# Will this change to a Trainium2 kernel pass its check?

The kernel runs 3 model parts in a row (wan, longf, mobilellm) on the 8 cores of one Trainium2 chip. It is written with Tile and Bass and kept as a source tree under src/, which a build step joins into one file. The check builds it, runs it in the instruction-level simulator with the race detector on, and compares the outputs with a reference. The source before the change passes.

## The change

~~~diff
--- a/src/common/exchange.py
+++ b/src/common/exchange.py
@@ -71,12 +71,13 @@
             engine.clobber_nop([engine.lower_ap(d if _is_ap(d) else d[:]) for d in t.dsts])
             engine.nop().then_inc(here, 1)
         t.dsts = []
-    def retire(self, name, engine):
-        t = self.open.pop(name)
-        gone = self.local(f"gone_{engine.engine.name}")
-        with self.tc.tile_critical(done={(gone, 1): t.srcs}):
-            engine.wait_ge(t.line.sent, t.leave)
-            engine.clobber_nop([engine.lower_ap(s if _is_ap(s) else s[:]) for s in t.srcs])
+    def retire(self, engine, *names):
+        ts = [self.open.pop(name) for name in names]
+        srcs, gone = [s for t in ts for s in t.srcs], self.local(f"gone_{engine.engine.name}")
+        with self.tc.tile_critical(done={(gone, 1): srcs}):
+            for t in ts:
+                engine.wait_ge(t.line.sent, t.leave)
+            engine.clobber_nop([engine.lower_ap(s if _is_ap(s) else s[:]) for s in srcs])
             engine.nop().then_inc(gone, 1)
     def swap(self, name, dst, src, line=None):
         return self.post(name, lambda r: [Send(r ^ 1, dst[:], src[:])], [dst], [src], line=line)
--- /dev/null
+++ b/src/common/pipeline.py
@@ -0,0 +1,12 @@
+def filled_and_kept(ctx, name, units, reads, writes):
+    nc, n = ctx.nc, len(units)
+    filled, kept = ctx.net.local(name + "_filled"), ctx.net.local(name + "_kept")
+    banks = [bank for bank, _, _, _ in units]
+    with ctx.tc.tile_critical(done={(filled, n): reads["pe"], (kept, n): [*banks, *reads["act"], *writes]}):
+        for u, (_, out, pairs, keep) in enumerate(units):
+            for i, (lhsT, rhs) in enumerate(pairs):
+                last = nc.tensor.matmul(out, lhsT, rhs, start=i == 0, stop=i == len(pairs) - 1)
+            last.then_inc(filled, 1)
+            nc.scalar.wait_ge(filled, u + 1)
+            keep().then_inc(kept, 1)
+
--- a/src/common/residual.py
+++ b/src/common/residual.py
@@ -8,7 +8,6 @@
         part, recv, t = sent[c]
         net.land(t, ctx.nc.vector)
         add(c, part, recv)
-        net.retire(f"{name}.{c}", ctx.nc.vector)
     for c in range(chunks + 1 + lag):
         ps = product(c) if c < chunks else None
         if late is not None:
@@ -16,5 +15,7 @@
         late = ps
         if c > lag:
             join(c - lag - 1)
+        if c == chunks + lag:
+            net.retire(ctx.nc.vector, *(f"{name}.{i}" for i in range(chunks)))
         yield
 
--- a/src/longf/layer.py
+++ b/src/longf/layer.py
@@ -25,8 +25,7 @@
     up = [sublayer.up(ctx, x1[t], hid[t]) for t in range(2)]
     play((look, 7), (out[0], 1), (look, 1), (out[0], 1), (look, 3), (out[0], 1), (look, 1), (out[0], 1), (look, 1), (out[0], 1), (out[1], 1),
          (out[0], 2), (out[1], 1), (out[0], 1))
-    for name in ("l_in", "l_k", "l_v"):
-        net.retire(name, nc.tensor)
+    net.retire(nc.tensor, "l_in", "l_k", "l_v")
     play((out[0], None))
     z2 = [sublayer.start_sum(ctx, x1[0][:], "b_down")]
     play((up[0], 1), (out[1], 1), (up[0], 1), (out[1], 2), (up[0], 1), (out[1], 1))
--- a/src/longf/sublayer.py
+++ b/src/longf/sublayer.py
@@ -23,7 +23,7 @@
     net.land(t, nc.vector)
     nc.vector.tensor_add(zb[:], z[:], recv[:])
     nc.gpsimd.tensor_add(z[:], z[:], recv[:])
-    net.retire(name, nc.vector)
+    net.retire(nc.vector, name)
     yield
     yield from centered(ctx, SUM, z, zb, a.next("l_mean"), a.next("l_rstd"), D, EPS)
     nc.vector.tensor_mul(zb[:], zb[:], wide(vec.col(gain, 0, KT), TILE))
--- a/src/mobilellm/layer.py
+++ b/src/mobilellm/layer.py
@@ -32,10 +32,9 @@
     ctx.m_rows_sent, ctx.m_holds = [], []
     drain(qkv.project(ctx, h))
     net.land(ctx.m_sent, nc.tensor)
-    for name in ("m_in", "m_rows"):
-        net.retire(name, nc.tensor)
+    net.retire(nc.tensor, "m_in", "m_rows")
     drain(attention.attend(ctx, [a["m_kv"], *ctx.m_kv_in]))
-    net.retire("m_kv", nc.tensor)
+    net.retire(nc.tensor, "m_kv")
     net.land(rows_sent, nc.vector)
     out = sublayer.attention_out(ctx, a["m_mix"])
     play((out, 4))
--- a/src/schedule.py
+++ b/src/schedule.py
@@ -25,10 +25,11 @@
     stages = wan_plan.STAGES + longf_plan.STAGES + mobilellm_plan.STAGES
     arena = Arena(sbuf, [*ring_bufs(stages, "w_cross"), *consts.bufs(stages), *wan_plan.bufs(), *longf_plan.bufs(stages[0]), *mobilellm_plan.bufs(stages[0])], stages)
     ctx = Ctx(nc, tc, ins, outs, arena, Banks(psum))
-    ctx.net, ctx.rank, ctx.tables = Net(tc), nc.partition_id(), Tables(nc)
-    ctx.stream = Stream(tc, arena, wan_plan.loads(ins, ctx.rank) + longf_plan.loads(ins) + mobilellm_plan.loads(ins), "w_up.4")
+    ctx.net, ctx.tables = Net(tc), Tables(nc)
     holds = [nc.dram_tensor(f"y{i}_hold", shape, BF16) for i, shape in enumerate(([1024, 1536], [640, 768]))]
     with tc.manual_schedule():
+        ctx.rank = nc.partition_id()
+        ctx.stream = Stream(tc, arena, wan_plan.loads(ins, ctx.rank) + longf_plan.loads(ins) + mobilellm_plan.loads(ins), "w_up.4")
         ctx.consts = consts.Consts(ctx)
         handed = []
         rest = wan.run(ctx, lambda c: (longf_qkv.halo_buffers(c), mobilellm.clear_first(c)), lambda: (longf_start.fetches(ctx), mobilellm_start.fetches(ctx)),
@@ -45,6 +46,5 @@
                 store(ctx, outs[i][:, :], holds[i][:, :])
         mobilellm.run(ctx, h, rows, stores)
         mobilellm.store_rows(ctx)
-    for name in list(ctx.net.open):
-        ctx.net.retire(name, nc.sync)
+    ctx.net.retire(nc.sync, *list(ctx.net.open))
 
--- a/src/wan/ffn.py
+++ b/src/wan/ffn.py
@@ -1,4 +1,5 @@
-from src.common.matmul import accumulate, parts
+from src.common.matmul import accumulate
+from src.common.pipeline import filled_and_kept
 from src.common.norms import column_sums, rsqrt
 from src.common.residual import share_and_add
 from src.common.tables import GELU
@@ -32,22 +33,18 @@
         for k in range(4 * c, 4 * c + 4):
             nc.vector.tensor_scalar(cen[:, k, :], cen[:, k, :], a["mod_plus"][:, 1, k:k + 1], mod(ctx, 3, k), op0=ALU.mult, op1=ALU.add)
         yield
-def up(ctx, tiles, t=None):
+def up(ctx, t):
     nc, vec, hid, h = ctx.nc, ctx.vecs["wan"], ctx.arena["hid"], ctx.arena["h2T"]
-    for m in tiles:
-        n = min(384, FF_OWN - 384 * (m // 3))
-        w = ctx.stream.get(f"w_up.{m // 3}", shape=(12, n))
-        at, size = 128 * (m % 3), min(128, FF_OWN - 128 * m)
-        if t is None:
-            ps = ctx.banks.take(ACC, (128, T), F32)
-            out, dst = parts(ps[:size], 2), hid[:size, m, :]
-            accumulate(nc, out, [(w[:, k, at:at + size], h[:, :, k, :]) for k in range(KT)])
-        else:
-            ps = ctx.banks.take(ACC, (128, 128), F32)
-            dst = hid[:size, m, 128 * t:128 * t + 128]
-            accumulate(nc, ps[:size], [(w[:, k, at:at + size], h[:, t, k, :]) for k in range(KT)])
+    for c in range(6):
+        n, units = min(384, FF_OWN - 384 * c), []
+        w = ctx.stream.get(f"w_up.{c}", shape=(12, n))
+        for m in range(3 * c, 3 * c + 3):
+            at, size, bank = 128 * (m % 3), min(128, FF_OWN - 128 * m), ctx.banks.take((4, 5, 6), (128, 128), F32)
+            keep = lambda m=m, size=size, bank=bank: nc.scalar.activation(
+                hid[:size, m, 128 * t:128 * t + 128], bank[:size], ACT.Gelu_apprx_tanh, bias=vec.col("b_up", m)[:size])
+            units.append((bank, bank[:size], [(w[:, k, at:at + size], h[:, t, k, :]) for k in range(KT)], keep))
         ctx.tables.use(GELU)
-        nc.scalar.activation(dst, ps[:size], ACT.Gelu_apprx_tanh, bias=vec.col("b_up", m)[:size])
+        filled_and_kept(ctx, "up", units, dict(pe=[ctx.stream.slots[f"w_up.{c}"], h], act=[vec.cols]), [hid])
         yield
 def halve(ctx, t, xb):
     ctx.nc.scalar.mul(ctx.arena["x2h"][:, t], xb[:], 0.5)
--- a/src/wan/layer.py
+++ b/src/wan/layer.py
@@ -77,7 +77,7 @@
     mod.biases(ctx)
     yield
     yield from source.finish(ctx, ctx.source_sent)
-    ctx.net.retire("source", ctx.nc.vector)
+    ctx.net.retire(ctx.nc.vector, "source")
     yield
 def run(ctx, clear_first, fetch_more, prepare, half_done):
     a, net, nc = ctx.arena, ctx.net, ctx.nc
@@ -103,8 +103,7 @@
         net.land(t, nc.tensor)
     play((look, 1), (pieces, 1), (look, 1), (pieces, 1), (look, 1), (pieces, 1), (look, 3), (pieces, 1), (look, 1), (pieces, None), (out[0], 1), (look, 1), (out[0], 1), (look, 1), (out[0], 1), (look, 1), (out[0], 1), (look, 1),
          (out[0], 1), (look, 1), (out[0], 1), (look, None), (out[0], 1), (query[0], 1))
-    for name in ("k_near", "k_far", "k_hop", "v_near", "v_far", "v_hop"):
-        net.retire(name, nc.tensor)
+    net.retire(nc.tensor, "k_near", "k_far", "k_hop", "v_near", "v_far", "v_hop")
     mix2, xb2 = [a.next("mixT") for _ in range(2)], [a.next("x2") for _ in range(2)]
     seek = [cross.attend(ctx, t, cq[t], stat[t], stat_in[t], rc[t], mix2[t]) for t in range(2)]
     out2 = [reduce.attention_out(ctx, t, "w_co", mix2[t], xb2[t], "in_co", res=xb[t], bias_row=2) for t in range(2)]
@@ -115,10 +114,10 @@
          (seek[1], 3), (out2[0], 1), (seek[1], 1), (out2[0], 1), (seek[1], 1), (out2[0], 1), (norm[0], 1), (seek[1], 1), (norm[0], 1),
          (seek[1], None), (out2[1], 1), (norm[0], 2), (out2[1], 1), (norm[0], 1), (out2[1], 1), (norm[0], 1), (out2[1], 1),
          (norm[0], 1))
-    up = [ffn.up(ctx, range(18), t) for t in range(2)]
-    play((up[0], 3), (out2[1], 1), (up[0], 1), (out2[1], 1), (up[0], 1), (out2[1], 1), (norm[1], 1), (up[0], 1), (norm[1], 1),
-         (ffn.halve(ctx, 0, xb2[0]), None), (up[0], 1), (norm[1], 1), (up[0], 1), (norm[1], None), (up[0], None), (ffn.halve(ctx, 1, xb2[1]), None), (prepare, 1),
-         (up[1], 3), (prepare, 1), (up[1], 3), (prepare, None), (up[1], None))
+    up = [ffn.up(ctx, t) for t in range(2)]
+    play((up[0], 1), (out2[1], 2), (up[0], 1), (out2[1], 1), (norm[1], 1), (up[0], 1), (norm[1], 2), (ffn.halve(ctx, 0, xb2[0]), None),
+         (up[0], 1), (norm[1], 2), (up[0], 1), (norm[1], None), (up[0], None), (ffn.halve(ctx, 1, xb2[1]), None), (prepare, 1),
+         (up[1], 1), (prepare, 1), (up[1], 1), (prepare, None), (up[1], None))
     down = ffn.down(ctx, half_done)
     play((down, 6))
     return down
--- a/src/wan/mod.py
+++ b/src/wan/mod.py
@@ -41,7 +41,7 @@
     nc.vector.tensor_add(a["mods"][:, at:at + RANKS * n], ps[:], ctx.vecs["b_mod"].col("b_mod", at, RANKS * n))
     i = 0 if at == 0 else 1
     nc.vector.tensor_scalar(a["mod_plus"][:, i, :], mod(ctx, 3 * i + 1, 0, KT), 1.0, None, op0=ALU.add)
-    ctx.net.retire(f"mod{n}", nc.vector)
+    ctx.net.retire(nc.vector, f"mod{n}")
     yield
 def biases(ctx):
     nc, a, vec = ctx.nc, ctx.arena, ctx.vecs["wan"]
--- a/src/wan/plan.py
+++ b/src/wan/plan.py
@@ -22,7 +22,7 @@
         Buf("mem_rows", (128, 2, 1536), BF16, s, "w_mem"), Buf("memT", (128, KT, MEM), BF16, "w_q", "w_mem"),
         Buf("ck_part", (128, 2, MEM), BF16, "w_mem", "w_att"), Buf("cv_part", (128, 2, 192), BF16, "w_mem", "w_att"),
         Buf("ck_sq", (128, 2, MEM), BF16, "w_mem", "w_mem"), Buf("ck_sum", (1, MEM), F32, "w_mem", "w_att"), Buf("ck_sums", (8, MEM), F32, s, "w_att"),
-        Buf("x0h", (128, KT, 128), BF16, s, "w_cross", copies=2), Buf("x2h", (128, 2, KT, 128), BF16, "w_up", "w_down"),
+        Buf("x0h", (128, KT, 128), BF16, s, "w_cross", copies=2), Buf("x2h", (128, 2, KT, 128), BF16, "w_up", "l_in"),
         Buf("hT", (128, 2, KT, 128), BF16, "w_mod", "w_q"),
         Buf("cs_rows", (128, 2, 2, 64), BF16, s, "w_kv"), Buf("cs_twice", (128, 2, 2, 128), BF16, s, "w_kv"),
         Buf("cosT", (128, T), F32, s, "w_q"), Buf("sinT", (128, T), F32, s, "w_q"),
@@ -40,10 +40,10 @@
         Buf("st", (128, 8), F32, s, "w_down", copies=6),
         Buf("mixT", (128, 6, 128), BF16, "w_att", "w_up", copies=2),
         Buf("x1", (128, KT, 128), BF16, "w_att", "w_ln2", copies=2), Buf("x2", (128, KT, 128), BF16, "w_cross", "w_up", copies=2),
-        Buf("part", (128, 4, 128), BF16, "w_att", "w_down", copies=6),
+        Buf("part", (128, 4, 128), BF16, "w_att", "l_qkv", copies=6),
         Buf("in_o", (128, 4, 128), BF16, "w_q", "w_cross", copies=6),
         Buf("in_co", (128, 4, 128), BF16, "w_att", "w_up", copies=6),
-        Buf("in_down", (128, 4, 128), BF16, "w_ln2", "w_down", copies=6),
+        Buf("in_down", (128, 4, 128), BF16, "w_ln2", "l_qkv", copies=6),
         Buf("cqT", (128, 6, 128), BF16, "w_att", "w_ln2", copies=2), Buf("csq", (128, 6, 128), BF16, "w_att", "w_cross", copies=1),
         Buf("cstat", (128, 1), F32, s, "w_down", copies=2), Buf("cstat_in", (128, 1), F32, s, "w_down", copies=2),
         Buf("rc", (128, 1), F32, s, "w_down", copies=2),
--- a/src/wan/proj.py
+++ b/src/wan/proj.py
@@ -41,7 +41,7 @@
     nc, a = ctx.nc, ctx.arena
     ctx.net.land(t, nc.vector)
     nc.vector.tensor_add(out[:], a[stat][:], a[stat_in][:])
-    ctx.net.retire(name, nc.vector)
+    ctx.net.retire(nc.vector, name)
     rsqrt(ctx, out[:], out[:], D, EPS)
 def row_sums(ctx, ring, name, sq, stat, stat_in, tokens):
     nc = ctx.nc
@@ -54,7 +54,7 @@
     nc = ctx.nc
     ctx.net.land(t, nc.vector)
     nc.vector.tensor_add(out[:], stat[:], stat_in[:])
-    ctx.net.retire(name, nc.vector)
+    ctx.net.retire(nc.vector, name)
     rsqrt(ctx, out[:], out[:], D, EPS, factor=SCALE)
 def values(ctx, weight, src, out):
     nc = ctx.nc
~~~

## Review

The change adds filled_and_kept in src/common/pipeline.py and batches Net.retire. What do Net, its local semaphores and the critical sections in src/common/exchange.py look like before the change?

~~~text
$ cat -n src/common/exchange.py | sed -n '1,80p'
1	from dataclasses import dataclass, field
2	from concourse.replica_groups import get_cc_xor_peer_info
3	N_ARMS = 128
4	RANKS = 8
5	GROUPS = (2, 4, 6)
6	@dataclass
7	class Send:
8	    to: int
9	    out: object
10	    src: object
11	    engines: int = 16
12	    def count(self, rank):
13	        return min(self.engines, 16 if (self.to ^ rank) < 4 else 8)
14	@dataclass
15	class Line:
16	    recv: object
17	    sent: object
18	    arrived: int = 0
19	    left: int = 0
20	@dataclass
21	class Transfer:
22	    line: Line
23	    arrive: int
24	    leave: int
25	    dsts: list
26	    srcs: list
27	def _mask(full, n):
28	    bits = [b for b in range(16) if full >> b & 1][:n]
29	    return sum(1 << b for b in bits)
30	class Net:
31	    def __init__(self, tc):
32	        self.tc, self.nc, self.open, self.shared = tc, tc.nc, {}, {}
33	        self.lines, self.turn, self.pairs = 0, 0, [[], []]
34	    def _peer(self, arm, rank, to, n):
35	        p = get_cc_xor_peer_info(arm.logical, rank ^ to, node_id_4=arm.node_id_4)
36	        return dict(pid=p.peer_pid, routing_id=p.peer_routing_id, dma_engine_mask=_mask(p.peer_dma_mask, n))
37	    def local(self, name):
38	        if name not in self.shared:
39	            self.shared[name] = self.tc.alloc_semaphore("net_" + name)
40	        return self.shared[name]
41	    def line(self, name):
42	        self.lines += 1
43	        return Line(*(self.tc.alloc_semaphore(f"{name}{self.lines}_{end}", fresh=True) for end in ("recv", "sent")))
44	    def post(self, name, table, dsts, srcs, after=None, line=None):
45	        nc = self.nc
46	        sends = {r: table(r) for r in range(RANKS)}
47	        arrive = {r: sum(s.count(q) for q in sends for s in sends[q] if s.to == r) for r in range(RANKS)}
48	        leave = {r: sum(s.count(r) for s in sends[r]) for r in range(RANKS)}
49	        line = line or self.line(name)
50	        all_in, all_out = max(arrive.values()), max(leave.values())
51	        line.arrived, line.left = line.arrived + all_in, line.left + all_out
52	        t = Transfer(line, line.arrived, line.left, dsts, srcs)
53	        posted = self.local("posted")
54	        with self.tc.tile_critical(done={(posted, 1): srcs + dsts}):
55	            if after is not None:
56	                nc.gpsimd.wait_ge(after.line.recv, after.arrive)
57	            for arm in nc.gpsimd.switch_core_id(n=N_ARMS):
58	                r = arm.logical % RANKS
59	                for s in sends[r]:
60	                    nc.gpsimd.remote_dma(s.out, s.src, remote_sem=line.recv, local_sem=line.sent, **self._peer(arm, r, s.to, s.count(r)))
61	                for sem, short in ((line.recv, all_in - arrive[r]), (line.sent, all_out - leave[r])):
62	                    if short:
63	                        nc.gpsimd.sem_inc(sem, short)
64	            nc.gpsimd.nop().then_inc(posted, 1)
65	        self.open[name] = t
66	        return t
67	    def land(self, t, engine):
68	        here = self.local(f"here_{engine.engine.name}")
69	        with self.tc.tile_critical(done={(here, 1): t.dsts}):
70	            engine.wait_ge(t.line.recv, t.arrive)
71	            engine.clobber_nop([engine.lower_ap(d if _is_ap(d) else d[:]) for d in t.dsts])
72	            engine.nop().then_inc(here, 1)
73	        t.dsts = []
74	    def retire(self, name, engine):
75	        t = self.open.pop(name)
76	        gone = self.local(f"gone_{engine.engine.name}")
77	        with self.tc.tile_critical(done={(gone, 1): t.srcs}):
78	            engine.wait_ge(t.line.sent, t.leave)
79	            engine.clobber_nop([engine.lower_ap(s if _is_ap(s) else s[:]) for s in t.srcs])
80	            engine.nop().then_inc(gone, 1)
~~~

The printed lines show that Net.local returns one shared semaphore per name, each critical adds 1, and waits inside use line counts that accumulate. They do not show where ffn.up gets its inputs. What do the present lines of src/wan/ffn.py do in up, down and the norm, and which PSUM banks and tiles do they use?

~~~text
$ cat -n src/wan/ffn.py | sed -n '1,80p'
1	from src.common.matmul import accumulate, parts
2	from src.common.norms import column_sums, rsqrt
3	from src.common.residual import share_and_add
4	from src.common.tables import GELU
5	from src.common.types import ACT, ALU, F32
6	from src.common.vectors import wide
7	from src.wan.config import D, EPS, FF_OWN, KT, T, UP_TILES
8	from src.wan.mod import mod
9	ACC = (0, 1, 2, 3, 4, 5, 6, 7)
10	def norm(ctx, t, xb):
11	    nc, a = ctx.nc, ctx.arena
12	    mean, rstd, sq = (a.next(n) for n in ("mean", "rstd", "sq2"))
13	    h = a["h2T"]
14	    cen = h[:, t]
15	    ps = ctx.banks.take((3,), (128, 128), F32)
16	    column_sums(ctx, ps[:], [xb[:, k, :] for k in range(KT)])
17	    yield
18	    nc.scalar.mul(mean[:], ps[:], 1.0 / D)
19	    for c in range(3):
20	        rows = slice(4 * c, 4 * c + 4)
21	        nc.vector.tensor_sub(cen[:, rows, :], xb[:, rows, :], mean[:].unsqueeze(1).broadcast_to([128, 4, 128]))
22	        nc.scalar.activation(sq[:, rows, :], cen[:, rows, :], ACT.Square)
23	    yield
24	    ps = ctx.banks.take((3,), (128, 128), F32)
25	    column_sums(ctx, ps[:], [sq[:, k, :] for k in range(KT)])
26	    yield
27	    rsqrt(ctx, rstd[:], ps[:], D, EPS)
28	    yield
29	    for c in range(3):
30	        rows = slice(4 * c, 4 * c + 4)
31	        nc.vector.tensor_mul(cen[:, rows, :], cen[:, rows, :], rstd[:].unsqueeze(1).broadcast_to([128, 4, 128]))
32	        for k in range(4 * c, 4 * c + 4):
33	            nc.vector.tensor_scalar(cen[:, k, :], cen[:, k, :], a["mod_plus"][:, 1, k:k + 1], mod(ctx, 3, k), op0=ALU.mult, op1=ALU.add)
34	        yield
35	def up(ctx, tiles, t=None):
36	    nc, vec, hid, h = ctx.nc, ctx.vecs["wan"], ctx.arena["hid"], ctx.arena["h2T"]
37	    for m in tiles:
38	        n = min(384, FF_OWN - 384 * (m // 3))
39	        w = ctx.stream.get(f"w_up.{m // 3}", shape=(12, n))
40	        at, size = 128 * (m % 3), min(128, FF_OWN - 128 * m)
41	        if t is None:
42	            ps = ctx.banks.take(ACC, (128, T), F32)
43	            out, dst = parts(ps[:size], 2), hid[:size, m, :]
44	            accumulate(nc, out, [(w[:, k, at:at + size], h[:, :, k, :]) for k in range(KT)])
45	        else:
46	            ps = ctx.banks.take(ACC, (128, 128), F32)
47	            dst = hid[:size, m, 128 * t:128 * t + 128]
48	            accumulate(nc, ps[:size], [(w[:, k, at:at + size], h[:, t, k, :]) for k in range(KT)])
49	        ctx.tables.use(GELU)
50	        nc.scalar.activation(dst, ps[:size], ACT.Gelu_apprx_tanh, bias=vec.col("b_up", m)[:size])
51	        yield
52	def halve(ctx, t, xb):
53	    ctx.nc.scalar.mul(ctx.arena["x2h"][:, t], xb[:], 0.5)
54	    yield
55	def down(ctx, half_done):
56	    nc, a, hid, out, bias = ctx.nc, ctx.arena, ctx.arena["hid"], ctx.arena["x3T"], ctx.arena["mod_bias"]
57	    def product(c):
58	        slot = f"w_down.{c}"
59	        w, last = ctx.stream.get(slot, shape=(17, 256)), ctx.stream.get(slot, 17 * 256, 64, (256,))
60	        ps = ctx.banks.take(ACC, (128, 2, T), F32)
61	        for j in range(2):
62	            at = 128 * j
63	            accumulate(nc, ps[:, j, :], [(w[:, k, at:at + 128], hid[:, k, :]) for k in range(UP_TILES - 1)]
64	                       + [(last[:, at:at + 128], hid[0:64, UP_TILES - 1, :])])
65	        return ps
66	    def finish(c, part, ps):
67	        for j in range(2):
68	            m = 2 * c + j
69	            nc.scalar.activation(_pair(part)[:, j, :], ps[:, j, :], ACT.Identity, bias=bias[:, 1, m:m + 1], scale=mod(ctx, 5, m))
70	        halves = _pair(part).rearrange("p m (h t) -> p h m t", h=2)
71	        nc.vector.tensor_add(halves, halves, a["x2h"][:, :, 2 * c:2 * c + 2, :])
72	    def add(c, part, got):
73	        nc.vector.tensor_add(out[:, 2 * c:2 * c + 2, :], _pair(part), _pair(got))
74	        if c < 3:
75	            nc.vector.tensor_copy(a["x3b"][:, :, 2 * c:2 * c + 2, :], out[:, 2 * c:2 * c + 2, :].rearrange("p m (b t) -> p b m t", t=32))
76	        if c == 2:
77	            half_done()
78	    yield from share_and_add(ctx, "w_down", "part", "in_down", 6, product, finish, add, lag=1)
79	def _pair(part):
80	    return part[:].rearrange("p a b -> p (a b)").rearrange("p (m t) -> p m t", m=2)
~~~

The printed lines do not yet show the order of the wan steps around ffn.up. What does src/wan/layer.py run beside up, and from which step do the tiles come?

~~~text
$ cat -n src/wan/layer.py | sed -n '70,130p'
70	    yield
71	def source_positions(ctx):
72	    yield from start.memory(ctx)
73	    yield from source.project(ctx)
74	    ctx.source_sent = source.send(ctx)
75	def before_out(ctx):
76	    yield from mod.land(ctx, 24, ctx.nc.tensor)
77	    mod.biases(ctx)
78	    yield
79	    yield from source.finish(ctx, ctx.source_sent)
80	    ctx.net.retire("source", ctx.nc.vector)
81	    yield
82	def run(ctx, clear_first, fetch_more, prepare, half_done):
83	    a, net, nc = ctx.arena, ctx.net, ctx.nc
84	    ctx.k_in, ctx.v_in, ctx.sums = [a.next("k_in") for _ in range(3)], [a.next("v_in") for _ in range(3)], {}
85	    res = begin(ctx, clear_first, fetch_more)
86	    k, v, small = keys(ctx), values(ctx), after_keys(ctx, res)
87	    play((k, 1), (small, 1), (k, HEADS + 1), (small, 1), (v, 2), (k, None), (v, None), (small, 1), (queries(ctx), None), (small, None))
88	    ctx.stream.hold(net, ctx.arrivals[-1])
89	    drain(mod.own_part(ctx, ["w_mod_b.0", "w_mod_b.1"]), source_positions(ctx))
90	    ctx.vecs["wan"].turn(TURN)
91	    proj.query_scale(ctx, "q", ctx.q_sums, a["qstat"], a["qstat_in"], a["rq"])
92	    pieces = before_out(ctx)
93	    for t in ctx.arrivals[:3]:
94	        net.land(t, nc.tensor)
95	    k_tiles = [a["k_own"], *ctx.k_in]
96	    v_rows = [v[:, t, :] for v in (a["v_own"], *ctx.v_in) for t in range(2)]
97	    mix, xb, cq, stat, stat_in, rc = ([a.next(n) for _ in range(2)] for n in ("mixT", "x1", "cqT", "cstat", "cstat_in", "rc"))
98	    look = attention.attend(ctx, k_tiles, v_rows, mix)
99	    out = [reduce.attention_out(ctx, t, "w_o", mix[t], xb[t], "in_o", half_res=res[t], scale=2, bias_row=0) for t in range(2)]
100	    query = [cross.queries(ctx, t, xb[t], cq[t], stat[t], stat_in[t]) for t in range(2)]
101	    play((look, 3))
102	    for t in ctx.arrivals[3:]:
103	        net.land(t, nc.tensor)
104	    play((look, 1), (pieces, 1), (look, 1), (pieces, 1), (look, 1), (pieces, 1), (look, 3), (pieces, 1), (look, 1), (pieces, None), (out[0], 1), (look, 1), (out[0], 1), (look, 1), (out[0], 1), (look, 1), (out[0], 1), (look, 1),
105	         (out[0], 1), (look, 1), (out[0], 1), (look, None), (out[0], 1), (query[0], 1))
106	    for name in ("k_near", "k_far", "k_hop", "v_near", "v_far", "v_hop"):
107	        net.retire(name, nc.tensor)
108	    mix2, xb2 = [a.next("mixT") for _ in range(2)], [a.next("x2") for _ in range(2)]
109	    seek = [cross.attend(ctx, t, cq[t], stat[t], stat_in[t], rc[t], mix2[t]) for t in range(2)]
110	    out2 = [reduce.attention_out(ctx, t, "w_co", mix2[t], xb2[t], "in_co", res=xb[t], bias_row=2) for t in range(2)]
111	    norm = [ffn.norm(ctx, t, xb2[t]) for t in range(2)]
112	    play((query[0], 1), (out[1], 1), (query[0], 2), (out[1], 1), (query[0], 1), (out[1], 1), (seek[0], 1), (out[1], 1), (seek[0], 3),
113	         (out[1], 1), (seek[0], 1), (out[1], 1), (seek[0], 1), (out[1], 1), (query[1], 1), (seek[0], 1), (query[1], 2), (seek[0], None),
114	         (out2[0], 1), (query[1], 1), (out2[0], 1), (query[1], 1), (out2[0], 1), (seek[1], 1), (out2[0], 1),
115	         (seek[1], 3), (out2[0], 1), (seek[1], 1), (out2[0], 1), (seek[1], 1), (out2[0], 1), (norm[0], 1), (seek[1], 1), (norm[0], 1),
116	         (seek[1], None), (out2[1], 1), (norm[0], 2), (out2[1], 1), (norm[0], 1), (out2[1], 1), (norm[0], 1), (out2[1], 1),
117	         (norm[0], 1))
118	    up = [ffn.up(ctx, range(18), t) for t in range(2)]
119	    play((up[0], 3), (out2[1], 1), (up[0], 1), (out2[1], 1), (up[0], 1), (out2[1], 1), (norm[1], 1), (up[0], 1), (norm[1], 1),
120	         (ffn.halve(ctx, 0, xb2[0]), None), (up[0], 1), (norm[1], 1), (up[0], 1), (norm[1], None), (up[0], None), (ffn.halve(ctx, 1, xb2[1]), None), (prepare, 1),
121	         (up[1], 3), (prepare, 1), (up[1], 3), (prepare, None), (up[1], None))
122	    down = ffn.down(ctx, half_done)
123	    play((down, 6))
124	    return down
~~~

The printed lines do not yet show the bank allocator. Where is banks.take called and Banks defined over the whole of src/, and with which bank tuples?

~~~text
$ grep -rnE 'banks\.take|class Banks|ACC\b|def take' src
src/wan/proj.py:5:ACC, TURN = (0, 1, 2, 3), (4, 5, 6, 7)
src/wan/proj.py:11:        ps = ctx.banks.take(ACC, (128, T), F32)
src/wan/proj.py:29:    ps = ctx.banks.take(TURN, (128, 2, T), F32)
src/wan/proj.py:36:    ps = ctx.banks.take(ACC, (128, T), F32)
src/wan/proj.py:48:    ps = ctx.banks.take(ring, (128, len(tokens)), F32)
src/wan/proj.py:64:            ps = ctx.banks.take(ACC, (128, 384), F32)
src/wan/reduce.py:5:ACC = (0, 1)
src/wan/reduce.py:9:        ps = ctx.banks.take(ACC, (128, 4, 128), F32)
src/wan/cross.py:9:S, TR, AV, ACC = (4, 5, 6, 7), (3,), (2,), (0, 1)
src/wan/cross.py:14:        ps[g] = ctx.banks.take(ACC, (128, n, 128), F32)
src/wan/cross.py:31:    ps = ctx.banks.take(ACC, (128, 1), F32)
src/wan/cross.py:41:        ps[u], st[u] = ctx.banks.take(S, (128, 2, 256), F32), a.next("st")
src/wan/cross.py:66:            out[g] = ctx.banks.take(AV, (128, 4, 128), F32)
src/wan/output.py:8:            ps = ctx.banks.take((4, 5, 6, 7), (128, 6, 128), BF16)
src/wan/source.py:6:ACC = (0, 1, 2, 3)
src/wan/source.py:13:        ps = ctx.banks.take(ACC, (128, MEM), F32)
src/wan/source.py:18:    ps = ctx.banks.take(ACC, (1, MEM), F32)
src/wan/source.py:22:        ps = ctx.banks.take(ACC, (128, COLS), F32)
src/wan/source.py:44:    ps = ctx.banks.take((3,), (128, MEM), F32)
src/wan/mod.py:9:    ps = ctx.banks.take(RING, (128, 12), BF16)
src/wan/mod.py:19:    cond, ps, own, rows = a["condT"], ctx.banks.take((0,), (128, n), F32), a.next("mod_own"), a.next("mod_rows")
src/wan/mod.py:28:    ps = ctx.banks.take((0,), (n, 128), F32)
src/wan/mod.py:38:    ps = ctx.banks.take((0,), (128, RANKS * n), F32)
src/wan/attention.py:13:        ps[u] = ctx.banks.take(S, (128, 1024), F32)
src/wan/attention.py:28:            out[g] = ctx.banks.take(AV, (128, 4, 128), F32)
src/wan/ffn.py:9:ACC = (0, 1, 2, 3, 4, 5, 6, 7)
src/wan/ffn.py:15:    ps = ctx.banks.take((3,), (128, 128), F32)
src/wan/ffn.py:24:    ps = ctx.banks.take((3,), (128, 128), F32)
src/wan/ffn.py:42:            ps = ctx.banks.take(ACC, (128, T), F32)
src/wan/ffn.py:46:            ps = ctx.banks.take(ACC, (128, 128), F32)
src/wan/ffn.py:60:        ps = ctx.banks.take(ACC, (128, 2, T), F32)
src/mobilellm/handover.py:21:    ps = ctx.banks.take((0, 1), (128, T), F32)
src/mobilellm/sublayer.py:8:ACC = (0, 1, 2)
src/mobilellm/sublayer.py:16:        ps = ctx.banks.take(ACC, (T, WIDTH), F32)
src/mobilellm/sublayer.py:38:        ps = ctx.banks.take((4, 5, 6), (128, m, T), BF16)
src/mobilellm/sublayer.py:61:            ps = ctx.banks.take((0, 1, 2, 3, 4, 5, 6, 7), (128, 4, T), F32)
src/mobilellm/sublayer.py:74:        ps = ctx.banks.take(ACC, (T, WIDTH), F32)
src/mobilellm/attention.py:14:        ps[h] = ctx.banks.take(S, (T, KEYS), F32)
src/mobilellm/attention.py:29:        out[i] = ctx.banks.take(AV, (HD, RATIO, T), F32)
src/mobilellm/qkv.py:5:ACC, TR = (0, 1), (2, 3)
(58 lines in all)
~~~

The changed ffn.up would run filled_and_kept for six groups and two t, with waits of 1 to 3 on a shared semaphore. Which docs/ lines describe criticals with done and what happens to their semaphores?

~~~text
$ grep -rnE 'done=|tile_critical|critical section|start(s)? at (zero|0)|wait_ge' docs
(library or docs, not printed)
~~~

The printed lines of src/wan/ffn.py show part and in_down in share_and_add with x2h read in finish. What are the whole plan lines for the tiles whose stage range the change widens?

~~~text
$ cat -n src/wan/plan.py | sed -n '1,70p'
1	from concourse import bass
2	from src.common.arena import Buf
3	from src.common.stream import Load, tall
4	from src.common.types import BF16, F32
5	from src.wan.config import FF_OWN, KT, MEM, T, UP_TILES
6	STAGES = ["w_start", "w_mod", "w_kv", "w_q", "w_mem", "w_att", "w_cross", "w_ln2", "w_up", "w_down", "w_out"]
7	def bufs():
8	    s = "w_start"
9	    return [
10	        Buf("cond_rows", (12, 128), BF16, s, s), Buf("condT", (128, 12), BF16, s, "w_att"),
11	        Buf("b_vrows", (72, 128), BF16, s, s), Buf("b_vcols", (128, 72), F32, s, "w_att"),
12	        Buf("e_vrows", (24, 128), BF16, s, "w_mod"), Buf("e_vcols", (128, 24), F32, s, "w_q"),
13	        Buf("w_vrows", (96, 128), BF16, s, "w_mem"), Buf("w_vcols", (128, 96), F32, s, "w_down"),
14	        Buf("s_vrows", (8, 128), BF16, s, "w_mem"), Buf("s_vcols", (128, 8), F32, s, "w_mem"),
15	        Buf("bg", (128, 12), F32, s, "w_q"), Buf("gg", (128, 2), F32, s, "w_mem"), Buf("bg_source", (128, 2), F32, s, "w_mem"),
16	        Buf("mod_own", (128, 6), F32, s, "w_att", copies=2), Buf("mod_rows", (6, 128), F32, s, "w_att", copies=2),
17	        Buf("mods_rows", (48, 128), F32, s, "w_att", copies=2), Buf("mods", (128, 72), F32, s, "w_down"),
18	        Buf("mod_plus", (128, 2, KT), F32, s, "w_up"), Buf("mod_bias", (128, 3, KT), F32, s, "w_down"),
19	        Buf("x_rows", (128, 2, 1536), BF16, s, "w_q"), Buf("n_rows", (128, 2, 1536), BF16, s, "w_mod"),
20	        Buf("bn", (128, 2, 3, 6), F32, s, s), Buf("mv", (128, 2, 2), F32, s, s),
21	        Buf("nT", (128, 2, KT, 128), BF16, s, "w_mod"),
22	        Buf("mem_rows", (128, 2, 1536), BF16, s, "w_mem"), Buf("memT", (128, KT, MEM), BF16, "w_q", "w_mem"),
23	        Buf("ck_part", (128, 2, MEM), BF16, "w_mem", "w_att"), Buf("cv_part", (128, 2, 192), BF16, "w_mem", "w_att"),
24	        Buf("ck_sq", (128, 2, MEM), BF16, "w_mem", "w_mem"), Buf("ck_sum", (1, MEM), F32, "w_mem", "w_att"), Buf("ck_sums", (8, MEM), F32, s, "w_att"),
25	        Buf("x0h", (128, KT, 128), BF16, s, "w_cross", copies=2), Buf("x2h", (128, 2, KT, 128), BF16, "w_up", "w_down"),
26	        Buf("hT", (128, 2, KT, 128), BF16, "w_mod", "w_q"),
27	        Buf("cs_rows", (128, 2, 2, 64), BF16, s, "w_kv"), Buf("cs_twice", (128, 2, 2, 128), BF16, s, "w_kv"),
28	        Buf("cosT", (128, T), F32, s, "w_q"), Buf("sinT", (128, T), F32, s, "w_q"),
29	        Buf("xg", (128, 2, T), BF16, "w_kv", "w_q", copies=3), Buf("sq", (128, 6, T), BF16, "w_kv", "w_q"),
30	        Buf("t1", (128, 2, T), F32, "w_kv", "w_q", copies=2), Buf("t3", (128, 2, T), F32, "w_kv", "w_kv", copies=3),
31	        Buf("kstat", (128, T), F32, "w_kv", "w_q"), Buf("kstat_in", (128, T), F32, s, "w_kv"),
32	        Buf("rk", (128, T), F32, "w_kv", "w_att", copies=2),
33	        Buf("qstat", (128, 2), F32, s, "w_down"), Buf("qstat_in", (128, 2), F32, s, "w_down"), Buf("rq", (128, 2), F32, s, "w_down"),
34	        Buf("ck", (128, 6, MEM), BF16, s, "w_ln2"), Buf("cv", (128, 2, 768), BF16, s, "w_ln2"),
35	        Buf("k_own", (128, 6, T), BF16, "w_kv", "w_att"), Buf("k_in", (128, 6, T), BF16, s, "w_att", copies=3),
36	        Buf("v_own", (128, 2, 768), BF16, "w_kv", "w_att"), Buf("v_in", (128, 2, 768), BF16, s, "w_att", copies=3),
37	        Buf("qT", (128, 6, T), BF16, "w_q", "w_att"),
38	        Buf("p", (128, 1024), BF16, "w_att", "w_ln2", copies=3),
39	        Buf("pT", (128, 8, 128), BF16, "w_att", "w_ln2", copies=2),
40	        Buf("st", (128, 8), F32, s, "w_down", copies=6),
41	        Buf("mixT", (128, 6, 128), BF16, "w_att", "w_up", copies=2),
42	        Buf("x1", (128, KT, 128), BF16, "w_att", "w_ln2", copies=2), Buf("x2", (128, KT, 128), BF16, "w_cross", "w_up", copies=2),
43	        Buf("part", (128, 4, 128), BF16, "w_att", "w_down", copies=6),
44	        Buf("in_o", (128, 4, 128), BF16, "w_q", "w_cross", copies=6),
45	        Buf("in_co", (128, 4, 128), BF16, "w_att", "w_up", copies=6),
46	        Buf("in_down", (128, 4, 128), BF16, "w_ln2", "w_down", copies=6),
47	        Buf("cqT", (128, 6, 128), BF16, "w_att", "w_ln2", copies=2), Buf("csq", (128, 6, 128), BF16, "w_att", "w_cross", copies=1),
48	        Buf("cstat", (128, 1), F32, s, "w_down", copies=2), Buf("cstat_in", (128, 1), F32, s, "w_down", copies=2),
49	        Buf("rc", (128, 1), F32, s, "w_down", copies=2),
50	        Buf("mean", (128, 128), F32, "w_ln2", "w_up", copies=2), Buf("rstd", (128, 128), F32, "w_ln2", "w_up", copies=2),
51	        Buf("sq2", (128, KT, 128), BF16, "w_ln2", "w_up"),
52	        Buf("h2T", (128, 2, KT, 128), BF16, "w_ln2", "w_up"),
53	        Buf("hid", (128, UP_TILES, T), BF16, "w_up", "w_down"),
54	        Buf("x3T", (128, KT, T), BF16, "w_down", "l_qkv"), Buf("x3b", (128, 8, 6, 32), BF16, "w_down", "l_att"),
55	        Buf("y_rows", (128, 2, 1536), BF16, "w_out", "m_out"),
56	    ]
57	def loads(ins, rank):
58	    out = [Load("w_mod_a", ((0, 128, (12, 384)), None, tall(ins["wan_w_mod"], bass.ds(rank * 384, 384))))]
59	    def tall12(w, c, n=384):
60	        out.append(Load(f"{w}.{c}", ((0, 128, (12, n)), None, tall(ins["wan_" + w], slice(384 * c, 384 * c + n)))))
61	    for w in ("w_k", "w_v", "w_q"):
62	        for c in range(2):
63	            tall12(w, c)
64	    for c in range(2):
65	        at = bass.ds(rank * 768 + 3072 + 384 * c, 384)
66	        out.append(Load(f"w_mod_b.{c}", ((0, 128, (12, 384)), None, tall(ins["wan_w_mod"], at))))
67	    out.append(Load("w_ckv", ((0, 128, (12, 192)), None, tall(ins["wan_w_ck"], slice(0, 192))),
68	                    ((12 * 192, 128, (12, 192)), None, tall(ins["wan_w_cv"], slice(0, 192)))))
69	    for w in ("w_o", "w_cq", "w_co"):
70	        for c in range(2):
~~~

The grep pointed to docs/trainium-docs/programming-models/02-tile.md lines 118 to 162: counts of a listed semaphore are rebased at each section's entry, so sharing up_filled is allowed. What do these lines demand for entry waits, PSUM banks and unlisted tiles within a section?

~~~text
$ cat -n docs/trainium-docs/programming-models/02-tile.md | sed -n '114,170p'
(library or docs, not printed)
~~~

docs lines 153 to 162 showed that in a section with done= Tile raises the body's own wait_ge on a listed semaphore by what that semaphore has counted before the section, and holds a body instruction behind prior work on the tensors that this instruction accesses. src/wan/plan.py imports Buf from src/common/arena.py. How does the arena place buffers by stage range, give copies, and how do Banks choose and build a bank?

~~~text
$ cat -n src/common/arena.py | sed -n '1,80p'
1	from dataclasses import dataclass
2	from concourse import bass, mybir
3	BANK = 2048
4	LIMIT = 212_800
5	@dataclass(frozen=True)
6	class Buf:
7	    name: str
8	    shape: tuple
9	    dtype: object
10	    first: str
11	    last: str
12	    copies: int = 1
13	    @property
14	    def slot_bytes(self):
15	        n = 1
16	        for d in self.shape[1:]:
17	            n *= d
18	        return -(-n * mybir.dt.size(self.dtype) // 32) * 32
19	    @property
20	    def bytes(self):
21	        return self.slot_bytes * self.copies
22	def place(bufs, stages):
23	    at = {s: i for i, s in enumerate(stages)}
24	    span = {b.name: (at[b.first], at[b.last]) for b in bufs}
25	    long = lambda b: 1 + span[b.name][1] - span[b.name][0]
26	    for key in (lambda b: -b.bytes * long(b), lambda b: -b.bytes * long(b) ** 2, lambda b: -b.bytes * long(b) ** 0.5,
27	                lambda b: (-long(b), -b.bytes), lambda b: -b.bytes, lambda b: (span[b.name][0], -b.bytes)):
28	        placed, lost = _lowest(sorted(bufs, key=key), span)
29	        if not lost:
30	            return placed
31	    raise AssertionError(f"SBUF plan: no room for {lost}")
32	def _lowest(bufs, span):
33	    placed = {}
34	    for b in bufs:
35	        lo, hi = span[b.name]
36	        assert lo <= hi, b.name
37	        taken = sorted((placed[o.name], placed[o.name] + o.bytes) for o in bufs
38	                       if o.name in placed and span[o.name][0] <= hi and lo <= span[o.name][1])
39	        off = 0
40	        for a, z in taken:
41	            if off + b.bytes <= a:
42	                break
43	            off = max(off, z)
44	        if off + b.bytes > LIMIT:
45	            return placed, b.name
46	        placed[b.name] = off
47	    return placed, None
48	class Arena:
49	    def __init__(self, pool, bufs, stages):
50	        self.pool, self.bufs = pool, {b.name: b for b in bufs}
51	        assert len(self.bufs) == len(bufs), "two buffers of one name"
52	        self.offsets, self.made, self.turn = place(bufs, stages), {}, {}
53	    def __getitem__(self, name):
54	        if name not in self.made:
55	            self.made[name] = self.next(name)
56	        return self.made[name]
57	    def next(self, name):
58	        b = self.bufs[name]
59	        turn = self.turn[name] = self.turn.get(name, -1) + 1
60	        off = self.offsets[name] + b.slot_bytes * (turn % b.copies)
61	        return self.pool.tile(list(b.shape), b.dtype, name=f"{name}_{turn}", offset=off)
62	class Banks:
63	    def __init__(self, pool):
64	        self.pool, self.turn, self.count = pool, {}, 0
65	    def take(self, ring, shape, dtype):
66	        turn = self.turn[ring] = self.turn.get(ring, -1) + 1
67	        self.count += 1
68	        bank = ring[turn % len(ring)]
69	        return self.pool.tile(list(shape), dtype, name=f"ps{self.count}", offset=bank * BANK)
~~~

Banks and Arena hand out pool tiles at fixed offsets. The printed lines do not yet show the shared residual routine whose retire the change moves to the end. In what order do post, land and retire run in src/common/residual.py, and when are part and in_down taken?

~~~text
$ cat -n src/common/residual.py | sed -n '1,30p'
1	def share_and_add(ctx, name, part_buf, recv_buf, chunks, product, finish, add, lag=3):
2	    net, lines, sent, late = ctx.net, ctx.net.pair_lines(chunks), [], None
3	    def send(c, ps):
4	        part, recv = ctx.arena.next(part_buf), ctx.arena.next(recv_buf)
5	        finish(c, part, ps)
6	        sent.append((part, recv, net.swap(f"{name}.{c}", recv, part, lines[c])))
7	    def join(c):
8	        part, recv, t = sent[c]
9	        net.land(t, ctx.nc.vector)
10	        add(c, part, recv)
11	        net.retire(f"{name}.{c}", ctx.nc.vector)
12	    for c in range(chunks + 1 + lag):
13	        ps = product(c) if c < chunks else None
14	        if late is not None:
15	            send(c - 1, late)
16	        late = ps
17	        if c > lag:
18	            join(c - lag - 1)
19	        yield
~~~

share_and_add keeps its last join and the new batched retire in the same last step. Hazards named: tiles re-placed or reused while part is still open, banks 4 to 6 held by others, counts of up_filled, engine orders. How does src/longf/layer.py interleave the remaining down steps and the first longf allocations?

~~~text
$ cat -n src/longf/layer.py | sed -n '1,70p'
1	from src.common.order import play
2	from src.longf import attention, handover, qkv, start, sublayer
3	from src.longf.config import T, TILE
4	def prepare(ctx):
5	    ctx.vecs["longf"].turn((4, 5, 6, 7))
6	    start.mask(ctx)
7	    yield
8	    ctx.nc.gpsimd.memset(ctx.arena["l_q"][:], 0.0)
9	    yield
10	def run(ctx, sent, beside, ready):
11	    a, net, nc = ctx.arena, ctx.net, ctx.nc
12	    handover.receive(ctx, sent)
13	    x = a["l_x"]
14	    half = lambda v, t: v[:, :, TILE * t:TILE * t + TILE]
15	    z = [sublayer.start_sum(ctx, half(x, t), "b_o") for t in range(2)]
16	    project = qkv.project(ctx)
17	    play((project, 1), (beside, 1), (project, 1), (beside, 1), (project, None), (beside, None))
18	    net.land(ctx.halo_k, nc.tensor)
19	    mix, x1, hid = ([a.next(n) for _ in range(2)] for n in ("l_mix", "l_x1", "l_hid"))
20	    look = attention.attend(ctx, mix)
21	    play((look, 3))
22	    net.land(ctx.halo_v, nc.tensor)
23	    lines = [net.pair_lines(2) for _ in range(2)]
24	    out = [sublayer.attention_out(ctx, t, lines[0][t], mix[t], z[t], x1[t]) for t in range(2)]
25	    up = [sublayer.up(ctx, x1[t], hid[t]) for t in range(2)]
26	    play((look, 7), (out[0], 1), (look, 1), (out[0], 1), (look, 3), (out[0], 1), (look, 1), (out[0], 1), (look, 1), (out[0], 1), (out[1], 1),
27	         (out[0], 2), (out[1], 1), (out[0], 1))
28	    for name in ("l_in", "l_k", "l_v"):
29	        net.retire(name, nc.tensor)
30	    play((out[0], None))
31	    z2 = [sublayer.start_sum(ctx, x1[0][:], "b_down")]
32	    play((up[0], 1), (out[1], 1), (up[0], 1), (out[1], 2), (up[0], 1), (out[1], 1))
33	    down = [sublayer.down(ctx, 0, lines[1][0], hid[0], z2[0], half(a["l_y"], 0))]
34	    play((down[0], 1), (out[1], 1), (down[0], 1), (out[1], None))
35	    z2.append(sublayer.start_sum(ctx, x1[1][:], "b_down"))
36	    play((up[1], 2), (down[0], 1), (up[1], 1))
37	    down.append(sublayer.down(ctx, 1, lines[1][1], hid[1], z2[1], half(a["l_y"], 1)))
38	    play((down[0], 2), (down[1], 1), (down[0], 1), (down[1], 1), (down[0], None), (down[1], None))
39	    ready()
~~~

The function place in src/common/arena.py sorts the buffers, with its first key by bytes times stages, and gives each the lowest free offset among those already placed whose stage ranges meet its own, so a wider range can move offsets. The printed lines do not show the longf buffers that may share bytes with part, in_down and x2h. What are their stages and copies in src/longf/plan.py?

~~~text
$ cat -n src/longf/plan.py | sed -n '1,60p'
1	from src.common.arena import Buf
2	from src.common.stream import Load, tall
3	from src.common.types import BF16, F32
4	from src.longf.config import FF_TILES, HEADS, KT, T, TILE, WINDOW
5	STAGES = ["l_in", "l_qkv", "l_att", "l_o", "l_up", "l_down", "l_out"]
6	def bufs(start):
7	    return [
8	        Buf("l_vrows", (64, 128), BF16, start, "w_up"), Buf("l_vcols", (128, 64), F32, "w_up", "l_out"),
9	        Buf("l_edge", (128, 2), F32, start, "w_up"), Buf("l_mask", (TILE, 2, WINDOW), BF16, "w_up", "l_att"),
10	        Buf("l_in", (128, 5, KT, 32), BF16, "w_kv", "l_in"), Buf("l_x", (128, KT, T), BF16, "l_in", "l_o"),
11	        Buf("l_q", (128, HEADS, T), BF16, "w_up", "l_att"),
12	        Buf("l_k", (128, 3, T), BF16, "l_qkv", "l_att"), Buf("l_v", (TILE, 2, 384), BF16, "l_qkv", "l_att"),
13	        Buf("l_k_in", (128, 3, T), BF16, start, "l_att", copies=2), Buf("l_v_in", (TILE, 2, 384), BF16, start, "l_att", copies=2),
14	        Buf("l_p", (TILE, WINDOW), BF16, "l_att", "l_att", copies=3), Buf("l_pT", (TILE, 5, TILE), BF16, "l_att", "l_att", copies=3),
15	        Buf("l_st", (TILE, 4), F32, start, "l_out", copies=6),
16	        Buf("l_mix", (128, 3, TILE), BF16, "l_att", "l_o", copies=2),
17	        Buf("l_part", (128, KT, TILE), BF16, "l_att", "l_down", copies=2),
18	        Buf("l_in_o", (128, KT, TILE), BF16, "w_down", "l_o", copies=2), Buf("l_in_d", (128, KT, TILE), BF16, "l_att", "l_down", copies=2),
19	        Buf("l_z", (128, KT, TILE), F32, "l_in", "l_out", copies=4), Buf("l_zb", (128, KT, TILE), BF16, "l_att", "l_out", copies=2),
20	        Buf("l_mean", (128, TILE), F32, "l_att", "l_out", copies=2), Buf("l_rstd", (128, TILE), F32, "l_att", "l_out", copies=2),
21	        Buf("l_x1", (128, KT, TILE), BF16, "l_att", "l_down", copies=2),
22	        Buf("l_pre", (128, KT, TILE), F32, "l_att", "l_down", copies=2), Buf("l_hid", (128, FF_TILES, TILE), BF16, "l_att", "l_down", copies=2),
23	        Buf("l_y", (128, KT, T), BF16, "l_down", "l_out"), Buf("l_rows", (TILE, 2, 768), BF16, "l_out", "m_out"),
24	    ]
25	def loads(ins):
26	    w = {n: ins["longf_w_" + n] for n in ("q", "k", "v", "o", "up", "down")}
27	    full = slice(0, 384)
28	    out = [
29	        Load("l_qk", ((0, 128, (6, 384)), None, tall(w["q"], full)), ((2304, 128, (6, 384)), None, tall(w["k"], full))),
30	        Load("l_vo", ((0, 128, (6, 384)), None, tall(w["v"], full)), ((2304, 128, (3, 768)), None, tall(w["o"], slice(0, 768)))),
31	    ]
32	    for c in range(2):
33	        out.append(Load(f"l_up.{c}", ((0, 128, (6, 768)), None, tall(w["up"], slice(768 * c, 768 * c + 768)))))
34	    for c in range(2):
35	        out.append(Load(f"l_down.{c}", ((0, 128, (12, 384)), None, tall(w["down"], slice(384 * c, 384 * c + 384)))))
36	    return out
~~~

The longf lines show that down's seventh step, whose finish reads x2h, runs after the first step of project, while the changed plan ends x2h at l_in. Does the first step of project in src/longf/qkv.py take l_k or l_v, whose range starts at l_qkv?

~~~text
$ cat -n src/longf/qkv.py | sed -n '1,60p'
1	from src.common.exchange import Send
2	from src.common.matmul import accumulate
3	from src.common.types import ACT, ALU, F32
4	from src.longf.config import KT, OWN, SCALE, T, TILE
5	RING = (0, 1, 2, 3)
6	def halo_buffers(ctx):
7	    a, nc = ctx.arena, ctx.nc
8	    ctx.l_k_in, ctx.l_v_in = ([a.next(n) for _ in range(2)] for n in ("l_k_in", "l_v_in"))
9	    for t in (*ctx.l_k_in, *ctx.l_v_in):
10	        nc.gpsimd.memset(t[:], 0.0)
11	def _halo(ctx, name, own, dst):
12	    def table(r):
13	        g, s = divmod(r, 2)
14	        return ([Send(2 * g + 2 + s, dst[0][:], own[:], 8)] if g < 3 else []) + ([Send(2 * g - 2 + s, dst[1][:], own[:], 8)] if g else [])
15	    return ctx.net.post(name, table, list(dst), [own])
16	def project(ctx):
17	    nc, a, vec = ctx.nc, ctx.arena, ctx.vecs["longf"]
18	    x, q, k, v = a["l_x"], a["l_q"], a["l_k"], a["l_v"]
19	    wq, wk = (ctx.stream.get("l_qk", off, shape=(6, 384)) for off in (0, 2304))
20	    wv = ctx.stream.get("l_vo", shape=(6, 384))
21	    def columns(w):
22	        ps = ctx.banks.take(RING, (128, 3, T), F32)
23	        for i in range(3):
24	            accumulate(nc, ps[:, i, :], [(w[:, c, 128 * i:128 * i + 128], x[:, c, :]) for c in range(KT)])
25	        return ps
26	    ps = columns(wk)
27	    yield
28	    rows = [ctx.banks.take(RING, (TILE, OWN), F32) for _ in range(2)]
29	    for t in range(2):
30	        accumulate(nc, rows[t][:], [(x[:, c, TILE * t:TILE * t + TILE], wv[:, c, :]) for c in range(KT)])
31	    for i in range(3):
32	        nc.scalar.activation(k[:, i, :], ps[:, i, :], ACT.Identity, bias=vec.col("b_k", i))
33	    ctx.halo_k = _halo(ctx, "l_k", k, ctx.l_k_in)
34	    yield
35	    ps = columns(wq)
36	    for t in range(2):
37	        nc.scalar.copy(v[:, t, :], rows[t][:])
38	    ctx.halo_v = _halo(ctx, "l_v", v, ctx.l_v_in)
39	    yield
40	    for b in range(2):
41	        half = slice(64 * b, 64 * b + 64)
42	        for i in range(3):
43	            nc.vector.tensor_scalar(q[half, 2 * i + b, :], ps[half, i, :], vec.col("b_q", i)[half], SCALE, op0=ALU.add, op1=ALU.mult)
44	    yield
~~~

project takes l_k and l_v first. Still open is where x2h, l_k and l_v lie: does the check find shared bytes, and does the kernel pass?

## Verdict

1. In filled_and_kept PE fills three banks in turn, and ACT keeps each one once that bank is filled. up_filled and up_kept are shared, but Tile adds the entry count to body waits. Three matmul stops and three activations meet the listed 3. The slot, h2T, vector columns, banks and hid are listed; closed.
2. Banks 4, 5, 6 replace ring 0 to 7. norm holds bank 3, reduce.py uses 0 and 1, and seek[1] ends before. down now starts at bank 0, so its held product 5 lies in bank 5 while project uses RING 0 to 3; closed. start.mask was not read.
3. Retire moves to the last step, which also holds the last join. part has six copies; the plays give out[0], out[1] and out2[0] seven steps each, before the buffers return; closed.
4. Weighs most: src/longf/qkv.py line 18 takes l_k and l_v (l_qkv) before down's seventh step reads x2h, now ending at l_in. First-fit by bytes times stages puts x2h near 158976 to 165120; l_part, l_in_d and l_x1, placed earlier than l_k and l_v, fill that range at l_att, so l_k and l_v likely lie elsewhere. part and in_down reach l_qkv. Worked by hand with the first key; likely, not proved.

Forecast: passes.

## The check

~~~text
tile_stack_wan_longf_mobilellm.py: 53 modules, 1937 lines
Relative error of output 0 in the simulator: 4.532e-03
Relative error of output 1 in the simulator: 7.582e-03
Relative error of output 2 in the simulator: 7.756e-03
1 passed
~~~

## What the pass rests on

The check passed with three outputs below 1e-2, so the likely disjoint bytes of x2h, l_k and l_v caused no failure. Does the safety of the three-bank section rest on the ACT wait on up_filled in src/common/pipeline.py?

In src/common/pipeline.py, nc.scalar.wait_ge(filled, u + 1) holds each activation until the last matmul of its own bank has incremented up_filled. Tile adds no waits between the instructions of a section body, so this line is the order between PE's writes and ACT's read of one bank. Without it ACT likely reads bank 4 in the first section before PE has written the new tile there, and finds bytes that another tensor left: a bad read, or a data race if PE has started. The counts of both listed semaphores stay complete, so no deadlock should follow.

~~~diff
--- a/src/common/pipeline.py
+++ b/src/common/pipeline.py
@@ -7,6 +7,5 @@
             for i, (lhsT, rhs) in enumerate(pairs):
                 last = nc.tensor.matmul(out, lhsT, rhs, start=i == 0, stop=i == len(pairs) - 1)
             last.then_inc(filled, 1)
-            nc.scalar.wait_ge(filled, u + 1)
             keep().then_inc(kept, 1)
 
~~~

The build should succeed and the run should fail at the Gelu activation of keep in src/wan/ffn.py: likely a bad read of a PSUM bank that still holds another tensor's bytes, otherwise a RaceCondition between PE and ACT.

~~~text
tile_stack_wan_longf_mobilellm.py: 53 modules, 1936 lines
E   concourse.bass_interp.WorkerRaceCondition: Worker process crashed during simulation: 1 (exit code 1), 2 (exit code 1), 3 (exit code 1), 4 (exit code 1), 5 (exit code 1), 6 (exit code 1)
E   Worker 1 raised bass_rust.PsumBankConflict: PSUM bank conflict (core 0): Activation READ(ps122_14263) and the earlier PE WRITE(ps122_14263) both use PSUM bank 4, partitions 0-31, and nothing orders them: the earlier instruction is PE instruction #2521 and engine Activation is only synchronized with PE instructions through #2511. Two engines may not access one 2048-byte PSUM bank within the same 32-partition quadrant at the same time, reads included and whether or not their bytes overlap (here partitions 0-127 on PE and 0-127 on Activation): the bank is one single-ported RAM per partition and the hardware does not arbitrate. On trn2 the NEFF runs to completion and NRT reports TRAINIUM_NC_ERROR_TYPE_PSUM_COLLISION (NRT_EXEC_COMPLETED_WITH_ERR, code 1004), a colliding read can return corrupted data and a colliding Activation or DVE write is mostly dropped; measured for every pairing of a PE write, an Activation read or write and a DVE read or write in one block, clean across quadrants and across banks. Order the two with a semaphore wait, or put them on different banks. (neuron-cc's
E   Prior Instruction I-14278 :  PE Matmult out=[dt.float32@ps122_14263_set:[[128, 128], [1, 128]]] in=[dt.bfloat16@h2T_0_13294_set+1152:[[3072, 128], [1, 128]], dt.bfloat16@ring_16_14258_set+3456:[[4608, 128], [1, 128]]] start_tensor_calc=False stop_tensor_calc=False tile_size=(128, 128) tile_position=(0, 0)  layer=timed_kernel
E   Current Instruction I-14281 : ACT Activation wait:S[net_here_PE]>=8 out=[dt.bfloat16@hid_0_14257_set:[[4608, 128], [1, 128]]] in=[dt.float32@ps122_14263_set:[[128, 128], [1, 128]], dt.float32@w_vcols_0_247_set+54:[[96, 128], [1, 1]], 1, 0] func=ActivationFunctionType.Gelu_apprx_tanh  update:S[net_up_kept]++1 layer=timed_kernel
E   Prior WRITE AP: PhysicalAccessPattern(ap=[[128, 128], [1, 128]], offset=0, dtype=dt.float32, dynamic_ap_info=None, memref='ps122_14263', memsetref='ps122_14263_set', shape_register=None, bass_ap=None)
E   Current READ AP: PhysicalAccessPattern(ap=[[128, 128], [1, 128]], offset=0, dtype=dt.float32, dynamic_ap_info=None, memref='ps122_14263', memsetref='ps122_14263_set', shape_register=None, bass_ap=None)
E   Prior Instruction Traceback:
E     File "test_sim_stack_wan_longf_mobilellm.py", line 1161, in test_tile_stack_wan_longf_mobilellm
E       _rtest()
E     File "test_sim_stack_wan_longf_mobilellm.py", line 867, in test_tile_stack_wan_longf_mobilellm
E       _ret = tile_stack_wan_longf_mobilellm_kernel(tc, ins, outs)
E     File "src/main.py:11, in tile_stack_wan_longf_mobilellm_kernel
E       schedule__run(tc, ins, outs, sbuf, psum)
E     File "src/schedule.py:35, in schedule__run
E       rest = wan_layer__run(ctx, lambda c: (longf_qkv__halo_buffers(c), mobilellm_layer__clear_first(c)), lambda: (longf_start__fetches(ctx), mobilellm_start__fetches(ctx)),
E     File "src/wan/layer.py:118, in wan_layer__run
E       common_order__play((up[0], 1), (out2[1], 2), (up[0], 1), (out2[1], 1), (norm[1], 1), (up[0], 1), (norm[1], 2), (wan_ffn__halve(ctx, 0, xb2[0]), None),
E     File "src/common/order.py:13, in common_order__play
E       next(stage, None)
E     File "src/wan/ffn.py:47, in wan_ffn__up
E       common_pipeline__filled_and_kept(ctx, "up", units, dict(pe=[ctx.stream.slots[f"w_up.{c}"], h], act=[vec.cols]), [hid])
E     File "src/common/pipeline.py:8, in common_pipeline__filled_and_kept
E       last = nc.tensor.matmul(out, lhsT, rhs, start=i == 0, stop=i == len(pairs) - 1)
E   Current Instruction Traceback:
E     File "test_sim_stack_wan_longf_mobilellm.py", line 1161, in test_tile_stack_wan_longf_mobilellm
E       _rtest()
E     File "test_sim_stack_wan_longf_mobilellm.py", line 867, in test_tile_stack_wan_longf_mobilellm
E       _ret = tile_stack_wan_longf_mobilellm_kernel(tc, ins, outs)
E     File "src/main.py:11, in tile_stack_wan_longf_mobilellm_kernel
E       schedule__run(tc, ins, outs, sbuf, psum)
E     File "src/schedule.py:35, in schedule__run
E       rest = wan_layer__run(ctx, lambda c: (longf_qkv__halo_buffers(c), mobilellm_layer__clear_first(c)), lambda: (longf_start__fetches(ctx), mobilellm_start__fetches(ctx)),
E     File "src/wan/layer.py:118, in wan_layer__run
E       common_order__play((up[0], 1), (out2[1], 2), (up[0], 1), (out2[1], 1), (norm[1], 1), (up[0], 1), (norm[1], 2), (wan_ffn__halve(ctx, 0, xb2[0]), None),
E     File "src/common/order.py:13, in common_order__play
E       next(stage, None)
E     File "src/wan/ffn.py:47, in wan_ffn__up
E       common_pipeline__filled_and_kept(ctx, "up", units, dict(pe=[ctx.stream.slots[f"w_up.{c}"], h], act=[vec.cols]), [hid])
E     File "src/common/pipeline.py:10, in common_pipeline__filled_and_kept
E       keep().then_inc(kept, 1)
E     File "src/wan/ffn.py:43, in <lambda>
E       keep = lambda m=m, size=size, bank=bank: nc.scalar.activation(
E   (The other workers' errors are in this exception's `raised`, and on stderr.)
1 failed
~~~

## Why

In filled_and_kept (src/common/pipeline.py) the last PE matmul of each unit increments up_filled, and ACT waits for u + 1 before the Gelu activation reads that unit's bank. Tile puts no waits of its own between the instructions of a tile_critical body (02-tile.md), so this line orders the read. With it the kernel passed. With only this line removed, worker 1 raised PsumBankConflict: nothing ordered ACT's read of ps122_14263 in bank 4 behind PE's Matmult I-14278, a write to the same tile with start and stop both False. No run isolates the batched retires, the wider stage ranges or the moved partition_id.

In these runs, the kernel passed where the Gelu activation of ffn.up was ordered behind its bank's matmuls, and failed where it was not.

Read before the verdict: src/common/exchange.py:1-80, src/wan/ffn.py:1-80, src/wan/layer.py:70-130, src/wan/plan.py:1-70, docs/trainium-docs/programming-models/02-tile.md:114-170, src/common/arena.py:1-80, src/common/residual.py:1-30, src/longf/layer.py:1-70, src/longf/plan.py:1-60, src/longf/qkv.py:1-60.
